# Will this change to a Trainium2 kernel pass its check?

The kernel runs 3 model parts in a row (dino, conformer, roberta) on the 8 cores of one Trainium2 chip. It is written with Tile and Bass and kept as a source tree under src/, which a build step joins into one file. The check builds it, runs it in the instruction-level simulator with the race detector on, and compares the outputs with a reference. The source before the change passes.

## The change

~~~diff
--- a/src/common/exchange.py
+++ b/src/common/exchange.py
@@ -35,9 +35,10 @@
     def __init__(self, tc, stack):
         self.tc, self.nc = tc, tc.nc
         self.stack = stack.enter_context(contextlib.ExitStack())
-        self.sems, self.leaving = {}, {}
+        self.sems, self.leaving, self.unannounced = {}, {}, {}
     def open(self, shared, sems):
         assert not any(map(any, self.leaving.values())), "sends whose sources nobody has waited for"
+        assert not self.unannounced, "sends that nobody has announced"
         assert len(set(sems)) == len(sems)
         self.stack.close()
         block = self.tc.collective(
@@ -79,6 +80,11 @@
         )
     def _arrival(self, transfer, count):
         self.cc.wait_inc(self.sems[transfer.sem], count, acquire=transfer.acquire)
+    def go_in_parts(self, transfer, last):
+        self.go(transfer, announce=False)
+        self.unannounced.setdefault(transfer.sem, []).append(transfer)
+        if last:
+            self.arrived(*self.unannounced.pop(transfer.sem))
     def arrived(self, *transfers):
         sem, acquire = self.sems[transfers[0].sem], [ap for t in transfers for ap in t.acquire]
         counts = [sum(t.counts[rank] for t in transfers) for rank in range(CORES)]
--- a/src/common/home.py
+++ b/src/common/home.py
@@ -11,10 +11,6 @@
     def transfer(self, sem, copies, part=lambda landed: landed):
         sends = lambda rank: copies(self.landed, rank)
         return Transfer(sem, sends, acquire=[part(self.landed)], sent=HOME_SENT)
-    def read(self, copies):
-        for _, rank in self.exchange.arms(ENG.SP):
-            for dst, src in copies(self.landed, rank):
-                self.nc.sync.dma_start(out=dst, in_=src)
     def store(self, *views):
         for i in range(0, len(views), 2):
             pair = views[i : i + 2]
--- a/src/conformer/mlp_1.py
+++ b/src/conformer/mlp_1.py
@@ -4,21 +4,33 @@
 from src.common.turns import of_tile, run_of
 from src.conformer.config import FIRST_TURN, D, NT, TAPS
 from src.conformer.mlp import Mlp
-from src.conformer.norm import counted, keep_warm, turn_of
+from src.conformer.norm import keep_warm, moments, turn_of
 def turn_slot(c, j, m):
     return turn_of(c, f"x{j}", m, "g_f1", "b_f1", lambda k: c.h[j][:, k, :])
 class Start:
     def __init__(self, c):
-        self.c = c
+        self.c, self.moments = c, {}
+    def _count(self, j, share):
+        shares = self.c.xs[j][:].rearrange("p (side share n) -> p share side n", side=2, share=2)
+        return self.moments[j].count(shares[:, share])
+    def count_early(self, *slots):
+        for j in slots:
+            self.moments[j] = moments(self.c)
+            self._count(j, 0)
+    def count(self, j):
+        last = self._count(j, 1)
+        self.moments[j].aggregate()
+        return last
     def normalize(self, bank):
         c = self.c
         c.prog.preload(ACTF.Sqrt)
         c.vec.make(0, bank, c.consts.ident, c.areas["parameters"])
-        m = counted(c, c.xs[0])
-        m.invert(SQRT)
-        self.own = turn_slot(c, 0, m)
+        self.counted = self.count(0)
+        self.moments[0].invert(SQRT)
+        self.own = turn_slot(c, 0, self.moments[0])
         self.own.normalize(run_of(0, FIRST_TURN[0][0]), c.xs[0][:, run_of(0, FIRST_TURN[0][0])])
     def turn(self):
+        keep_warm(self.c, 2, (self.counted,))
         tiles = range(FIRST_TURN[0][0])
         self.own.turn(tiles)
         for k in tiles:
@@ -27,12 +39,10 @@
     nc = c.nc
     with c.areas["mlp"] as c.ph:
         mlp = c.mlp = Mlp(c, "f1", c.f1up, c.f1down, "b_f1up")
-        turns, moments = {}, {}
-        def count(j):
-            moments[j] = counted(c, c.xs[j])
+        turns, count = {}, start.count
         def normed(j):
-            moments[j].invert(SQRT)
-            turns[j] = turn_slot(c, j, moments[j])
+            start.moments[j].invert(SQRT)
+            turns[j] = turn_slot(c, j, start.moments[j])
             return turns[j].normalize(slice(0, D), c.xs[j][:])
         def turned(j, act=True):
             for k in (0, 4):
--- a/src/conformer/norm.py
+++ b/src/conformer/norm.py
@@ -4,11 +4,6 @@
 from src.conformer.config import D, EPS
 def moments(c, chunks=2):
     return Moments(c.prog, c.areas["work"], chunks, EPS)
-def counted(c, x):
-    m = moments(c)
-    m.count(*(x[:, i * 512 : (i + 1) * 512] for i in range(2)))
-    m.aggregate()
-    return m
 def turn_of(c, name, m, gain, shift, dst_of, func=ACTF.Identity):
     rows = c.areas["rows"].tile([P, D], BF16, f"rows_{name}", tag="rows")
     affine = lambda k: (c.vec(gain, k), c.vec(shift, k))
--- a/src/conformer/plan.py
+++ b/src/conformer/plan.py
@@ -33,11 +33,10 @@
             other = other + bit - rank // bit % 2 * (2 * bit)
     return other % CORES
 class Conformer(Layer):
-    def __init__(self, prog, ins, out, x_home):
+    def __init__(self, prog, ins, out):
         super().__init__(prog, "conformer", AREAS, ins, out)
-        self.x_home = x_home
-        self.diagonals, self.unannounced = 0, {}
-        self.plan_loads()
+        self.diagonals = 0
+        self.xs = [self.areas["x_in"].tile([P, D], BF16, f"x_{j}") for j in range(SLOTS)]
     def plan_loads(self):
         w = lambda name, per, **how: weight(name, self.ins[name], per, **how)
         self.f1up, self.f1down, self.wk, self.wq = w("w_f1up", 1), w("w_f1down", 2), w("w_k", 2), w("w_q", 2)
@@ -61,8 +60,7 @@
         loads = [*self.vec.loads(area), rotary, self.along.load(area)]
         return [load.on(self.nc.scalar) for load in loads]
     def place(self):
-        keep, x_in = self.areas["keep"], self.areas["x_in"]
-        self.xs = [x_in.tile([P, D], BF16, f"x_{j}") for j in range(SLOTS)]
+        keep = self.areas["keep"]
         self.h = [keep.tile([P, NT, P], BF16, f"h{j}") for j in range(SLOTS)]
         self.part = {j: keep.tile([P, 2, 512], BF16, f"part{j}") for j in (1, 2, 3)}
         self.q_recv, self.k_recv, self.mix_recv = (keep.tile([P, CORES, P], BF16, f"{t}_recv") for t in ("q", "k", "mix"))
--- a/src/conformer/traffic.py
+++ b/src/conformer/traffic.py
@@ -1,7 +1,7 @@
 from src.common.exchange import Transfer
 from src.common.home import HOME_SENT
 from src.common.names import CORES, P
-from src.conformer.config import D, HALO_TILES, OUT_GROUPS, SLOTS
+from src.conformer.config import HALO_TILES, OUT_GROUPS
 _PARTS = ("p10", "p11", "p2", "p3")
 QUERY_SLOTS = (range(4, 8), range(0, 4))
 STEP_SLOTS = (4, 5, 6, 7, 3, 2, 1, 0)
@@ -20,22 +20,12 @@
 def open_late(c, next_x):
     recv = [t[:] for t in (*c.halo_recv, *c.h[1:], *c.part.values())]
     c.exchange.open([*recv, next_x[:, 1, :], c.home.landed], LATE)
-def load_x(c):
-    low, high, whole = slice(0, D // 2), slice(D // 2, D), slice(0, D)
-    parts = ((0, low), (0, high), *((j, whole) for j in range(1, SLOTS)))
-    rows = lambda core: slice(core * P, (core + 1) * P)
-    c.x_home.read(lambda landed, rank: [(c.xs[j][:, cols], landed[rows(rank ^ j), cols]) for j, cols in parts])
 def share_tokens(c):
     c.exchange.go(*(Transfer.across(f"f2_h{j}", j, (c.h[j][:], c.h[0][:]), sent="sent") for j in (1, 2, 3)))
 def send_part(c, name, j, half, src, sent):
     sem = f"{name}_p{j}{half if j == 1 else ''}"
     t = Transfer.across(sem, j, (c.part[j][:, half, :], src), sent=sent)
-    announce_last(c, sem, t, j == 1 or half == 1)
-def announce_last(c, sem, transfer, last):
-    c.exchange.go(transfer, announce=False)
-    c.unannounced.setdefault(sem, []).append(transfer)
-    if last:
-        c.exchange.arrived(*c.unannounced.pop(sem))
+    c.exchange.go_in_parts(t, j == 1 or half == 1)
 def all_to_all(c, name, dst, src):
     c.exchange.all_to_all(name, dst, src, "R p S n -> S p R n")
 def send_queries(c, src):
@@ -46,7 +36,7 @@
 def send_mix(c, s, src):
     sem = f"mix{MIX_SHARES[s]}"
     transfer = Transfer.across(sem, s, (c.mix_recv[:, s, :], src), half=True, sent="mix_sent")
-    announce_last(c, sem, transfer, s == MIX_SHARES[s])
+    c.exchange.go_in_parts(transfer, s == MIX_SHARES[s])
 def send_halo(c, g):
     recv, src, shape = c.halo_recv[g], c.edges[g], c.edges[g].shape
     zeros = c.consts.zeros[:, 0 : shape[2] * shape[3]].rearrange("p (a b) -> p a b", b=shape[3])
@@ -63,5 +53,5 @@
     to_next = Transfer.across(f"x{i}", 1, (peers, own), sent=HOME_SENT)
     home = lambda landed, rank: [(0, landed[P * rank : P * (rank + 1), lo : lo + n], own)]
     c.exchange.go(to_next)
-    announce_last(c, "out", c.home.transfer("out", home), i == len(OUT_GROUPS) - 1)
+    c.exchange.go_in_parts(c.home.transfer("out", home), i == len(OUT_GROUPS) - 1)
 
--- a/src/dino/down.py
+++ b/src/dino/down.py
@@ -16,7 +16,7 @@
     scale, residual = k.down_cols[:, 0, m : m + 1], k.x2h[:, part, m, :]
     k.nc.vector.scalar_tensor_tensor(out=y[:], in0=acc, scalar=scale, in1=residual, op0=ALU.mult, op1=ALU.add)
     return y
-def mlp_down(k, beside, ahead):
+def mlp_down(k, next_x, beside, ahead):
     with k.areas["down"] as lease, k.areas["rows_ps"] as turned_ps:
         ps = k.areas["down_ps"]
         todo = [(c, (m, part)) for c, (m0, n, part) in enumerate(OUT_CHUNKS) for m in range(m0, m0 + n)]
@@ -34,7 +34,7 @@
             turn_tiles(k.nc, to, lambda g: y[:, g * TG : (g + 1) * TG], k.consts.ident[:], range(G))
             if m == m0 + n - 1:
                 copy(k.nc, k.rows[c][:], turned[c][:, :, 0 : n * P], on_act=i != awaited)
-                hand_over(k, c)
+                hand_over(k, c, next_x)
         for i, half in halves:
             item = todo[i][1]
             if half == 0:
--- a/src/dino/traffic.py
+++ b/src/dino/traffic.py
@@ -6,12 +6,12 @@
 ATTENTION = (*(f"h{c}" for c in range(NC)), "gotA", "gotB")
 MLP = (
     "ln2_0", "ln2_1", *(f"hid{c}" for c in range(NFC)), "x2", "rows", HOME_SENT,
-    *(f"next{c}" for c, (m0, _, _) in enumerate(OUT_CHUNKS) if m0 < KN),
+    *sorted({f"next{m0}" for m0, _, _ in OUT_CHUNKS if m0 < KN}),
 )
 def open_attention(k):
     k.exchange.open([k.h[:], k.gotA[:], k.gotB[:]], ATTENTION)
-def open_mlp(k):
-    k.exchange.open([k.h2all[:], k.hid_got[:], k.x2h[:], k.home.landed], MLP)
+def open_mlp(k, next_x):
+    k.exchange.open([k.h2all[:], k.hid_got[:], k.x2h[:], k.home.landed, *(x[:] for x in next_x)], MLP)
 def to_pair(k, sem, *copies):
     k.exchange.go(Transfer.across(sem, 1, *copies))
 def exchange_heads(k):
@@ -37,20 +37,33 @@
     first, col = first_run(rank, part), output_tile(m0, rank % 2)
     runs = landed.rearrange("(s p) n -> p s n", p=TG)
     return runs[:, first : first + G, col * P : (col + n) * P]
-def readers(c, rank):
-    m0, _, part = OUT_CHUNKS[c]
-    first, middle = first_run(rank, part), NEXT_T // 2 // TG
-    of_die = (first <= middle + 1, first + G > middle)
-    return [core for core in range(CORES) if m0 < KN and of_die[core // DIE]]
-def hand_over(k, c):
-    if OUT_CHUNKS[c][0] < KN:
-        by_way = lambda rank: sorted(readers(c, rank), key=lambda to: -(to ^ rank))
-        copies = lambda landed, rank: [(to, place(c, landed, rank), k.rows[c][:]) for to in by_way(rank)]
-        k.exchange.go(k.home.transfer(f"next{c}", copies))
+def pieces(rank, part):
+    found = []
+    for g in range(G):
+        first = TG * (first_run(rank, part) + g)
+        for tile in range(NEXT_T // P):
+            lo, hi = max(first, P * tile), min(first + TG, P * (tile + 1))
+            if lo < hi:
+                found.append((tile, lo - P * tile, g, lo - first, hi - lo))
+    return found
+def hand_over(k, c, next_x):
+    m0, n, part = OUT_CHUNKS[c]
+    if m0 >= KN:
+        return
+    cols = lambda side: slice(output_tile(m0, side) * P, (output_tile(m0, side) + n) * P)
+    def sends(rank):
+        copies = []
+        for tile, row, g, at, size in pieces(rank, part):
+            first = tile // DIE * DIE
+            for core in range(first, first + DIE):
+                to, src = next_x[core ^ tile], k.rows[c][at : at + size, g, :]
+                copies.append((core, to[row : row + size, cols(rank % 2)], src))
+        return sorted(copies, key=lambda copy: copy[0] // DIE == rank // DIE)
+    acquire = [x[:, cols(side)] for x in next_x for side in range(2)]
+    k.exchange.go_in_parts(Transfer(f"next{m0}", sends, acquire, half=True, sent=HOME_SENT), part == 1)
 def send_home(k):
-    def copies(landed, rank):
-        missing = [c for c in range(len(OUT_CHUNKS)) if 0 not in readers(c, rank)]
-        return [(0, place(c, landed, rank), k.rows[c][:]) for c in missing]
+    chunks = range(len(OUT_CHUNKS))
+    copies = lambda landed, rank: [(0, place(c, landed, rank), k.rows[c][:]) for c in chunks]
     k.exchange.go(k.home.transfer("rows", copies))
     k.exchange.sent(HOME_SENT, [t[:] for t in k.rows], block=True)
 
--- a/src/schedule.py
+++ b/src/schedule.py
@@ -7,7 +7,7 @@
 from src.conformer.mlp_1 import Start, mlp_1
 from src.conformer.mlp_2 import mlp_2
 from src.conformer.plan import Conformer
-from src.conformer.traffic import load_x, open_early, open_late
+from src.conformer.traffic import open_early, open_late
 from src.dino.attention import attend
 from src.dino.down import mlp_down
 from src.dino.gate_up import rest_of_hidden
@@ -36,22 +36,24 @@
         ln1_and_qk(k)
         attend(k)
         k.place_mlp()
-        open_mlp(k)
+        self.conformer = Conformer(self.prog, self.ins[1], self.outs[1])
+        open_mlp(k, self.conformer.xs)
         oproj_ln2_gate_up(k)
         rest_of_hidden(k)
-        self.conformer = Conformer(self.prog, self.ins[1], self.outs[1], self.dino.home)
+        self.conformer.plan_loads()
         self.conformer.place()
         self.conformer.make_constants()
         self.stream.upto(self.conformer.f1up, depth=EASY)
         self.start = Start(self.conformer)
-        mlp_down(k, self.beside_down, self.start.turn)
+        mlp_down(k, self.conformer.xs, self.beside_down, self.start.turn)
     def beside_down(self, i):
-        if i == 8:
-            load_x(self.conformer)
-            self.stream.upto(self.conformer.f1down, depth=BRISK)
+        if i == 9:
+            self.start.count_early(0, 1)
         if i == 10:
+            self.start.count_early(2, 3)
             bank = self.dino.areas["down_ps"].tile([P, 1024], BF16, "vectors", tag="down")
             self.start.normalize(bank)
+            self.stream.upto(self.conformer.f1down, behind=self.start.counted, depth=BRISK)
     def run_conformer(self):
         c = self.conformer
         self.backlog.add(self.dino.home)
~~~

## Review

The diff replaces a read of x from the home buffer by direct sends into the Conformer's x tiles, and splits the LayerNorm counting into Start.count_early and Start.count. The hunk in src/conformer/mlp_1.py drops counted and calls moments per slot and count per share. What do the lines of mlp_1.py around that hunk do with the counts, the moments and the x tiles?

~~~text
$ cat -n src/conformer/mlp_1.py | sed -n '1,75p'
1	from src.common.names import ACTF, ALU, BF16, P
2	from src.common.norm import SQRT
3	from src.common.stream import BRISK
4	from src.common.turns import of_tile, run_of
5	from src.conformer.config import FIRST_TURN, D, NT, TAPS
6	from src.conformer.mlp import Mlp
7	from src.conformer.norm import counted, keep_warm, turn_of
8	def turn_slot(c, j, m):
9	    return turn_of(c, f"x{j}", m, "g_f1", "b_f1", lambda k: c.h[j][:, k, :])
10	class Start:
11	    def __init__(self, c):
12	        self.c = c
13	    def normalize(self, bank):
14	        c = self.c
15	        c.prog.preload(ACTF.Sqrt)
16	        c.vec.make(0, bank, c.consts.ident, c.areas["parameters"])
17	        m = counted(c, c.xs[0])
18	        m.invert(SQRT)
19	        self.own = turn_slot(c, 0, m)
20	        self.own.normalize(run_of(0, FIRST_TURN[0][0]), c.xs[0][:, run_of(0, FIRST_TURN[0][0])])
21	    def turn(self):
22	        tiles = range(FIRST_TURN[0][0])
23	        self.own.turn(tiles)
24	        for k in tiles:
25	            self.own.read(k, FIRST_TURN[0][1])
26	def mlp_1(c, start, beside):
27	    nc = c.nc
28	    with c.areas["mlp"] as c.ph:
29	        mlp = c.mlp = Mlp(c, "f1", c.f1up, c.f1down, "b_f1up")
30	        turns, moments = {}, {}
31	        def count(j):
32	            moments[j] = counted(c, c.xs[j])
33	        def normed(j):
34	            moments[j].invert(SQRT)
35	            turns[j] = turn_slot(c, j, moments[j])
36	            return turns[j].normalize(slice(0, D), c.xs[j][:])
37	        def turned(j, act=True):
38	            for k in (0, 4):
39	                turns[j].turn(range(k, k + 4))
40	            for k in range(NT):
41	                turns[j].read(k, act and k >= 4)
42	        own, partner = mlp.up_begin(0), mlp.up_begin(1)
43	        c.diag = c.areas["taps"].tile([P, TAPS * NT, P], BF16, "diag")
44	        def first(k):
45	            if k < 4:
46	                own.by_k(k)
47	            if k == 1:
48	                count(1)
49	            if k == 3:
50	                normed(1)
51	                c.stream.upto(c.wo_loads[-1], depth=BRISK)
52	        start.own.in_step(of_tile(c.xs[0]), FIRST_TURN, first, begun=True)
53	        turned(1)
54	        for sums, k in ((own, 4), (own, 5), (partner, 0), (partner, 1), (partner, 2)):
55	            sums.by_k(k)
56	        count(2)
57	        normed(2)
58	        for sums, k in ((own, 6), (partner, 3), (own, 7), (partner, 4)):
59	            sums.by_k(k)
60	        count(3)
61	        turned(2)
62	        partner.by_k(5, 6, 7)
63	        normed(3)
64	        c.turn_block(2)
65	        c.prog.preload(ACTF.Silu)
66	        mlp.silu(0, own)
67	        mlp.silu(1, partner)
68	        c.double_rotary()
69	        mlp.up_slot(2, lambda: turned(3, act=False))
70	        c.turn_vectors()
71	        c.along.make_half_selectors(c.areas["parameters"])
72	        nc.vector.tensor_scalar(mlp.hid[0][:], mlp.hid[0][:], 0.5, None, ALU.mult)
73	        mlp.up_slots_alone((3,))
74	        c.f1up.end()
75	        c.more_taps(30)
~~~

The lines show count, then invert and turn_slot per slot, so the old order kept few moments alive; counts 1, 2 and 3 came one at a time at lines 48, 56 and 60, and now four sets are opened before line 52. Line 2 imports SQRT from the common norm module, and line 7 imports counted from src/conformer/norm.py, which by the diff builds a Moments; that class likely stands in the common module. Which tiles does Moments take, from which pool, and what does count write and return?

~~~text
$ cat -n src/common/norm.py | sed -n '1,60p'
1	from src.common.names import ACTF, ALU, F32, I32, P
2	SQRT, POW, EXP, NEWTON = "sqrt", "pow", "exp", "newton"
3	RSQRT_MAGIC = float(0x5F1FFFF9)
4	RSQRT_C1, RSQRT_K1 = 2.38924456, 0.703952253
5	RSQRT_ALPHA = RSQRT_K1 * RSQRT_K1
6	RSQRT_SIGMA = 4.0 / (RSQRT_K1 * RSQRT_ALPHA) ** 2
7	class Moments:
8	    def __init__(self, prog, lease, chunks, eps, rows=P):
9	        self.nc, self.consts, self.lease, self.eps, self.n = prog.nc, prog.consts, lease, eps, rows
10	        self.stats = lease.tile([P, chunks, 6], F32, "stats", tag=f"stats{chunks}", bufs=2)
11	        self.chunks, self.counts = 0, []
12	    def small(self, name, dtype=F32, width=1, bufs=2):
13	        return self.lease.tile([P, width], dtype, name, bufs=bufs)[0 : self.n]
14	    def count(self, *chunks):
15	        for x in chunks:
16	            self.last = self.nc.vector.bn_stats(out=self.stats[0 : self.n, self.chunks, :], in_=x)
17	            self.chunks += 1
18	            self.counts.append(self.last)
19	        return self.last
20	    def aggregate(self):
21	        mv = self.small("mv", width=2, bufs=3)
22	        self.nc.vector.bn_aggr(out=mv, in_=self.stats[0 : self.n, 0 : self.chunks, :].rearrange("p a b -> p (a b)"))
23	        self.mean, self.var = mv[:, 0:1], mv[:, 1:2]
24	    def invert(self, how):
25	        {SQRT: self._by_sqrt, POW: self._by_pow, EXP: self._by_exp, NEWTON: self._by_newton}[how]()
26	    def finish(self, how):
27	        self.aggregate()
28	        self.invert(how)
29	        return self
30	    def root(self, var=None, scale=1.0):
31	        self.ve = self.small("ve", bufs=3)
32	        var = self.var if var is None else var
33	        self.nc.scalar.activation(self.ve, var, ACTF.Sqrt, bias=self.consts.epsilon(self.eps)[0 : self.n], scale=scale)
34	    def invert_root(self):
35	        self.rstd = self.small("rs", bufs=3)
36	        self.nc.vector.reciprocal(self.rstd, self.ve)
37	    def _by_sqrt(self):
38	        self.root()
39	        self.invert_root()
40	    def _by_exp(self):
41	        self.rstd = self.small("rs", bufs=3)
42	        self.nc.scalar.activation(self.rstd, self.var, ACTF.Ln, bias=self.consts.epsilon(self.eps)[0 : self.n])
43	        self.nc.scalar.activation(self.rstd, self.rstd, ACTF.Exp, scale=-0.5)
44	    def _by_pow(self):
45	        ve, self.rstd = self.small("ve", bufs=3), self.small("rs", bufs=3)
46	        self.nc.vector.tensor_scalar(ve, self.var, self.eps, None, ALU.add)
47	        self.nc.gpsimd.tensor_tensor(out=self.rstd, in0=ve, in1=self.consts.minus_half[0 : self.n], op=ALU.pow)
48	    def _by_newton(self):
49	        nc = self.nc
50	        v, t, w, t2 = (self.small(f"rs_{name}") for name in ("v", "t", "w", "t2"))
51	        y, y0 = self.small("rs_y"), self.small("rs_y0", I32)
52	        guess = y0.bitcast(F32)
53	        nc.vector.tensor_scalar(v, self.var, self.eps, RSQRT_SIGMA, ALU.add, ALU.mult)
54	        nc.vector.tensor_scalar(y0, v.bitcast(I32), -0.5, RSQRT_MAGIC, ALU.mult, ALU.add)
55	        nc.vector.scalar_tensor_tensor(out=t, in0=guess, scalar=guess, in1=v, op0=ALU.mult, op1=ALU.mult)
56	        nc.vector.scalar_tensor_tensor(out=w, in0=t, scalar=-RSQRT_C1, in1=guess, op0=ALU.add, op1=ALU.mult)
57	        nc.vector.scalar_tensor_tensor(out=t2, in0=w, scalar=w, in1=v, op0=ALU.mult, op1=ALU.mult)
58	        nc.vector.scalar_tensor_tensor(out=y, in0=t2, scalar=-3.0 / RSQRT_ALPHA, in1=w, op0=ALU.add, op1=ALU.mult)
59	        self.rstd = y
60	    def normalize(self, out, x):
~~~

Lines 10 and 14-23 show one stats tile per Moments, tag stats2 with bufs=2, written by each count and read by aggregate; count_early(2, 3) opens a third and fourth before slot 0 has its second count and aggregate. Other hazards: next{m0} counts that two parts can share, and x_in bytes still in use by dino when the sends land. Where is the lease's tile method, and does it pass bufs on?

~~~text
$ grep -rnE 'def tile\(|bufs=bufs|\.tile_pool|class Lease|class Area|def release|\.release\(' src
src/dino/ln2.py:16:    def tile(self, m):
src/common/norm.py:13:        return self.lease.tile([P, width], dtype, name, bufs=bufs)[0 : self.n]
src/common/arena.py:47:        return self.pool.tile(shape, dtype, name=name, tag=tag or f"{name}.{self.tags}", bufs=bufs, offset=at)
src/common/arena.py:55:class Area:
src/common/arena.py:62:class Lease:
src/common/arena.py:66:    def tile(self, shape, dtype, name, tag=None, bufs=None):
src/common/arena.py:113:    def release(self, t):
src/common/softmax.py:12:        self.small = lambda name, n=1: lease.tile([P, n], F32, f"{name}{n}", bufs=bufs)
src/roberta/start.py:22:    k.release(k.x_ps[X, g])
src/roberta/start.py:29:        k.release(ps)
src/roberta/guard.py:49:        self.k.release(self.bank)
src/roberta/guard.py:85:                k.release(t)
src/roberta/plan.py:75:    def release(self, t):
src/roberta/plan.py:76:        self.banks.release(t)
src/roberta/plan.py:86:        self.release(ps)
src/roberta/attention.py:22:        self.k.release(ps)
src/roberta/attention.py:54:        k.release(ps)
src/roberta/attention.py:66:        self.k.release(s)
src/roberta/attention.py:76:        k.release(ps)
src/roberta/attention.py:96:        k.release(st)
src/roberta/attention.py:111:        k.release(ps)
src/roberta/attention.py:124:        k.release(ps)
src/roberta/attention.py:136:        k.release(ps)
src/roberta/ffn.py:33:            k.release(ps)
src/roberta/ffn.py:43:            k.release(ps)
src/roberta/ffn.py:54:            k.release(t)
src/roberta/ffn.py:69:        k.release(ps)
~~~

The lines put Lease.tile at src/common/arena.py:66 and a pool.tile call at line 47, which passes tag and bufs on. Does the lease hand a tile of tag stats2 to a rotating pool slot, or to an own place?

~~~text
$ cat -n src/common/arena.py | sed -n '1,80p'
1	from concourse.tile import free_sbuf_bytes_per_partition
2	from src.common.names import BANK, BANKS, F32, bytes_of
3	GRAIN = 32
4	class Space:
5	    def __init__(self, size):
6	        self.free = [(0, size)]
7	    def take(self, n, high=False):
8	        gaps = reversed(self.free) if high else self.free
9	        gap = next((g for g in gaps if g[1] - g[0] >= n), None)
10	        if gap is None:
11	            return None
12	        first, end = gap
13	        at = end - n if high else first
14	        i = self.free.index(gap)
15	        self.free[i : i + 1] = [g for g in ((first, at), (at + n, end)) if g[0] < g[1]]
16	        return at
17	    def give(self, at, n):
18	        self.free = sorted([*self.free, (at, at + n)])
19	        joined = []
20	        for first, end in self.free:
21	            if joined and joined[-1][1] == first:
22	                joined[-1] = (joined[-1][0], end)
23	            else:
24	                joined.append((first, end))
25	        self.free = joined
26	class Memory:
27	    def __init__(self, pool, size, grain):
28	        self.pool, self.grain, self.space = pool, grain, Space(size)
29	        self.taken = {}
30	        self.tags = 0
31	    def grains(self, n):
32	        return -(-n // self.grain) * self.grain
33	    def take(self, n, who, high=False):
34	        n = self.grains(n)
35	        at = self.space.take(n, high)
36	        if at is None:
37	            raise MemoryError(f"{who} wants {n} bytes; free: {self.space.free}; taken:\n{self.map()}")
38	        self.taken[at] = n, who
39	        return at
40	    def give(self, at):
41	        n, _ = self.taken.pop(at)
42	        self.space.give(at, n)
43	    def map(self):
44	        return "\n".join(f"  {at:6d} {n:6d} {who}" for at, (n, who) in sorted(self.taken.items()))
45	    def place(self, at, shape, dtype, name, bufs=1, tag=None):
46	        self.tags += 1
47	        return self.pool.tile(shape, dtype, name=name, tag=tag or f"{name}.{self.tags}", bufs=bufs, offset=at)
48	class Arena:
49	    def __init__(self, tc, stack):
50	        size = free_sbuf_bytes_per_partition(tc) // GRAIN * GRAIN
51	        self.sbuf = Memory(stack.enter_context(tc.sbuf_pool(name="sbuf", bufs=1)), size, GRAIN)
52	        self.psum = Memory(stack.enter_context(tc.psum_pool(name="psum", bufs=1)), BANK * BANKS, BANK)
53	    def areas(self, layer, *areas):
54	        return {a.name: Lease(self.psum if a.banks else self.sbuf, layer, a) for a in areas}
55	class Area:
56	    def __init__(self, name, kib=0, banks=0, whole=False, bufs=1):
57	        self.name, self.banks, self.whole, self.bufs = name, banks, whole, bufs
58	        self.size = BANK * banks or 1024 * kib
59	class Ring:
60	    def __init__(self, at, size, bufs, tag):
61	        self.at, self.size, self.bufs, self.tag = at, size, bufs, tag
62	class Lease:
63	    def __init__(self, memory, layer, area):
64	        self.memory, self.area, self.name = memory, area, f"{layer} {area.name}"
65	        self.rings, self.used, self.at = {}, 0, None
66	    def tile(self, shape, dtype, name, tag=None, bufs=None):
67	        tag, bufs = tag or name, bufs or self.area.bufs
68	        if tag not in self.rings:
69	            size = self.memory.grains(bytes_of(shape, dtype))
70	            self.memory.tags += 1
71	            self.rings[tag] = Ring(self._take(size * bufs, tag), size, bufs, f"{self.name}.{tag}.{self.memory.tags}")
72	        ring = self.rings[tag]
73	        assert bytes_of(shape, dtype) <= ring.size, f"{name}: larger than the first tile of {ring.tag}"
74	        return self.memory.place(ring.at, shape, dtype, name, ring.bufs, ring.tag)
75	    def _take(self, n, tag):
76	        self.used += n
77	        if self.used > self.area.size:
78	            raise MemoryError(f"{self.name}: {self.used} bytes with {tag}, its plan says {self.area.size}")
79	        if not self.area.whole:
80	            return self.memory.take(n, f"{self.name}.{tag}")
~~~

Lines 74 and 47 show that the lease hands tag stats2 to pool.tile with the ring's bufs, so the third Moments reuses a place of the first; lines 77-78 raise an error when an area exceeds its planned size. From pool.tile at line 47, this asks where the library defines it, and how it reacts when a rotated slot is taken while the older tile is still to be used.

~~~text
$ grep -rnE 'def tile\(|release|rotat|use after|slot' lib/concourse/tile.py
(library or docs, not printed)
~~~

The hits in concourse/tile.py do not show the reaction to reuse. This follows the rotation from there into the docs: what do the pages say of a tile of a tag with bufs whose predecessor is used later?

~~~text
$ grep -rnE 'bufs.*(later|older|previous|deadlock|rotat|reuse|wait|release|live)|(stale|released|evicted|older).* tile|tile.*(released|stale|evicted)' docs
(library or docs, not printed)
~~~

The hits include docs/trainium-docs/programming-models/02-tile.md, line 48, on tiles placed with an offset as line 47 of arena.py does, but its rule on the older tile was cut short. What does the page say about when a rotated slot is freed, and what becomes of an instruction on the older tile that follows the newer tile's first write?

~~~text
$ cat -n docs/trainium-docs/programming-models/02-tile.md | sed -n '20,66p'
(library or docs, not printed)
~~~

Line 48 of 02-tile.md says that a newer tile's first write waits until the older tile on its bytes has had its last use. So the third count would wait for the first aggregate, traced later; can the scheduler reorder them? This asks how src sets the scheduling order, and where keep_warm and other users of these counts lie.

~~~text
$ grep -rnE 'manual_schedule|TileContext\(|program_order|in_order|tile_critical|priority|add_dep|\bmoments\(|Moments\(|counted\(|def keep_warm|beside\(|def upto|bn_stats' src
src/dino/down.py:51:                beside(i)
src/dino/attention.py:86:    with k.tc.tile_critical(name="attention", done=done):
src/dino/ln1.py:11:        self.norm = Moments(k.prog, lease, 3, EPS, self.n)
src/schedule.py:24:        with tc.manual_schedule():
src/common/norm.py:16:            self.last = self.nc.vector.bn_stats(out=self.stats[0 : self.n, self.chunks, :], in_=x)
src/common/stream.py:64:    def upto(self, weight, behind=None, depth=RING):
src/common/stream.py:80:        with self.tc.tile_critical(name=load.name, done={(sem, 16 * len(copies)): [load.tile]}) as section:
src/common/order.py:57:    with layer.tc.tile_critical(name=name, done=done):
src/roberta/norm.py:11:        self.moments = Moments(k.prog, k.areas["small"], 3, EPS)
src/conformer/norm.py:5:def moments(c, chunks=2):
src/conformer/norm.py:6:    return Moments(c.prog, c.areas["work"], chunks, EPS)
src/conformer/norm.py:7:def counted(c, x):
src/conformer/norm.py:8:    m = moments(c)
src/conformer/norm.py:19:        self.accs, self.moments = {}, moments(c, len(groups))
src/conformer/norm.py:38:def keep_warm(c, n, counts=()):
src/conformer/mlp_1.py:17:        m = counted(c, c.xs[0])
src/conformer/mlp_1.py:32:            moments[j] = counted(c, c.xs[j])
src/conformer/mlp_1.py:84:        beside()
src/conformer/mlp.py:47:        with c.tc.tile_critical(name=f"{self.name}_down", done=done):
src/conformer/mlp.py:54:                        beside()
src/conformer/mlp.py:66:        self.moments = moments(self.c, len(COLS))
src/conformer/mlp_2.py:18:        beside("up")
src/conformer/mlp_2.py:30:        beside("rows")
src/conformer/conv.py:81:        m = moments(c, 3)
src/conformer/attention.py:114:            beside()
~~~

src/schedule.py:24 opens manual_schedule, and bn_stats stands only at src/common/norm.py:16 in src; src/conformer/norm.py:5-6 keeps the default chunks of 2. From that hit: does manual_schedule hold each engine's instructions in traced order, so that the third count stays ahead of the first aggregate, and how do the pages treat tiles whose turns then cross?

~~~text
$ grep -rnE 'manual_schedule|Deadlock detected' docs/trainium-docs/programming-models/02-tile.md
(library or docs, not printed)
~~~

src/dino/down.py:51 is where beside(i) is called, so this read asks at which values of i the hook fires, and whether calls at i equal to 9 and 10 come in that order.

~~~text
$ cat -n src/dino/down.py | sed -n '14,60p'
14	    m, part = item
15	    y = lease.tile([P, TL], BF16, "y")
16	    scale, residual = k.down_cols[:, 0, m : m + 1], k.x2h[:, part, m, :]
17	    k.nc.vector.scalar_tensor_tensor(out=y[:], in0=acc, scalar=scale, in1=residual, op0=ALU.mult, op1=ALU.add)
18	    return y
19	def mlp_down(k, beside, ahead):
20	    with k.areas["down"] as lease, k.areas["rows_ps"] as turned_ps:
21	        ps = k.areas["down_ps"]
22	        todo = [(c, (m, part)) for c, (m0, n, part) in enumerate(OUT_CHUNKS) for m in range(m0, m0 + n)]
23	        accs, ys, turned, ready = {}, {}, {}, []
24	        halves = [(i, 0) for i in range(AHEAD)] + [(i, 1) for i in range(AHEAD)]
25	        halves += [(i, half) for i in range(AHEAD, len(todo)) for half in (0, 1)]
26	        awaited = max(i for i, (_, (m, _)) in enumerate(todo) if m < KN)
27	        def leave(i):
28	            c, (m, _) = todo[i]
29	            m0, n, _ = OUT_CHUNKS[c]
30	            if m == m0:
31	                turned[c] = turned_ps.tile([TG, G, 512], BF16, "turned")
32	            to = lambda g: turned[c][:, g, (m - m0) * P : (m - m0 + 1) * P]
33	            y = ys.pop(i)
34	            turn_tiles(k.nc, to, lambda g: y[:, g * TG : (g + 1) * TG], k.consts.ident[:], range(G))
35	            if m == m0 + n - 1:
36	                copy(k.nc, k.rows[c][:], turned[c][:, :, 0 : n * P], on_act=i != awaited)
37	                hand_over(k, c)
38	        for i, half in halves:
39	            item = todo[i][1]
40	            if half == 0:
41	                accs[i] = ps.tile([P, 512], F32, "down")[:, 0:TL]
42	            at = FT // 2 if ready == [awaited] else FT
43	            down(k, item, accs[i], half, range(at))
44	            if ready:
45	                leave(ready.pop(0))
46	            if at < FT:
47	                down(k, item, accs[i], half, range(at, FT))
48	            if half == 1:
49	                ys[i] = finish_tile(k, item, accs.pop(i), lease)
50	                ready.append(i)
51	                beside(i)
52	        ps.end()
53	        ahead()
54	        leave(ready.pop(0))
55	    send_home(k)
56	    k.w_down.end()
57	    k.areas["mlp"].end()
58	    k.areas["keep"].end()
~~~

Line 206 of 02-tile.md, on manual_schedule regions, says that the compile stops when an instruction needs a pool slot and nothing but a later instruction of the same engine frees it, and line 51 of down.py fires the hook once per finished tile, in rising i. From src/schedule.py:24: does the manual region pass engines, or hold every engine, and does it enclose the run of mlp_down and of the slots that the change opens?

~~~text
$ cat -n src/schedule.py | sed -n '14,74p'
14	from src.dino.ln2 import oproj_ln2_gate_up
15	from src.dino.plan import Dino
16	from src.dino.start import ln1_and_qk
17	from src.dino.traffic import open_attention, open_mlp
18	from src.roberta.plan import Roberta
19	from src.roberta.stages import layers
20	from src.roberta.start import prepare
21	def run(tc, ins, outs):
22	    with contextlib.ExitStack() as stack:
23	        schedule = Schedule(Program(tc, stack), ins, outs)
24	        with tc.manual_schedule():
25	            schedule.run_dino()
26	            schedule.run_conformer()
27	            schedule.run_roberta()
28	class Schedule:
29	    def __init__(self, prog, ins, outs):
30	        self.prog, self.ins, self.outs = prog, ins, outs
31	        self.stream, self.backlog = prog.stream, prog.backlog
32	    def run_dino(self):
33	        k = self.dino = Dino(self.prog, self.ins[0], self.outs[0])
34	        k.place_attention()
35	        open_attention(k)
36	        ln1_and_qk(k)
37	        attend(k)
38	        k.place_mlp()
39	        open_mlp(k)
40	        oproj_ln2_gate_up(k)
41	        rest_of_hidden(k)
42	        self.conformer = Conformer(self.prog, self.ins[1], self.outs[1], self.dino.home)
43	        self.conformer.place()
44	        self.conformer.make_constants()
45	        self.stream.upto(self.conformer.f1up, depth=EASY)
46	        self.start = Start(self.conformer)
47	        mlp_down(k, self.beside_down, self.start.turn)
48	    def beside_down(self, i):
49	        if i == 8:
50	            load_x(self.conformer)
51	            self.stream.upto(self.conformer.f1down, depth=BRISK)
52	        if i == 10:
53	            bank = self.dino.areas["down_ps"].tile([P, 1024], BF16, "vectors", tag="down")
54	            self.start.normalize(bank)
55	    def run_conformer(self):
56	        c = self.conformer
57	        self.backlog.add(self.dino.home)
58	        open_early(c)
59	        mlp_1(c, self.start, lambda: self.backlog.run(3))
60	        attention(c, lambda: self.backlog.run(2))
61	        self.roberta = Roberta(self.prog, self.ins[2], self.outs[2])
62	        open_late(c, self.roberta.x_in)
63	        convolution(c)
64	        mlp_2(c, self.roberta.x_in, self.beside_mlp_2)
65	        self.backlog.add(c.home)
66	    def beside_mlp_2(self, what):
67	        if what == "up":
68	            self.stream.upto(self.roberta.w[0, "w_v"], depth=BRISK)
69	            prepare(self.roberta)
70	        elif what == "rows":
71	            self.stream.upto(self.roberta.w[0, "w_up"], depth=STEADY)
72	    def run_roberta(self):
73	        layers(self.roberta, self.backlog.run)
~~~

Line 24 of schedule.py opens manual_schedule without engines around run_dino, so each engine keeps the written order there. The hook does count_early(0, 1), then count_early(2, 3), then normalize. One risk would end the build earlier: count now hands bn_stats at src/common/norm.py:16 a share of two side runs. Does the library's bn_stats refuse such an input?

~~~text
$ grep -rnE 'bn_stats.*(shape|free|dim|elem|in_|contig|512|stride)|def bn_stats|BN_STATS_FMAX' lib/concourse
(library or docs, not printed)
~~~

The hits, bass_primitives_rust.pyi lines 635 and 649 and dve_rust.pyi lines 29-30, show a size limit but no check of a two-run input, so that point stays open. The written order of the counts against the two stats places is decided by lines that were read. Does the run on the changed kernel stop there?

## Verdict

1. The change opens four Moments ahead of need: slots 0 and 1 at i == 9, slots 2 and 3 at i == 10, before Start.normalize. Each gets its first count at once.
2. src/common/norm.py:10 takes a stats tile of tag stats2 with bufs=2. src/conformer/norm.py:5-6 keeps the default of 2 chunks in the work area, and arena.py:66-74 and 47 pass both bufs and tag to pool.tile. The change raises neither.
3. Before, counted did both counts and aggregate in a row (mlp_1.py:17 and 32), so a stats tile had its last use before the next was opened.
4. Now the third stats tile takes the place of the first. Its first bn_stats waits for the last use of the first tile (02-tile.md:48). That use, bn_aggr of slot 0 at norm.py:22, is written later, in normalize. The fourth likewise waits for slot 1, aggregated only in mlp_1.
5. bn_stats and bn_aggr both run on nc.vector. schedule.py:24 opens manual_schedule without engines around run_dino, run_conformer and run_roberta, so they keep the written order (02-tile.md:184). Line 206 there says such an order stops the compile as a deadlock.
6. Open, weighed lower: the x tiles' earlier place against dino's memory, the next{m0} counts over two parts, and the shape of bn_stats' input. An error in these could show earlier, but nothing read makes one fire. The crossing of stats slots decides.

Forecast: deadlock.

## The check

~~~text
tile_stack_dino_conformer_roberta_b.py: 48 modules, 3576 lines
E   concourse.bass_interp.DeadlockException: Deadlock detected!
E   Tile stats_11851 (needed by I-11852, InstBNStats from src/common/norm.py:16) is waiting for a slot of tag 'conformer work.stats2.363' of pool 'sbuf' (bufs=2); all of that tag's slots are held by stats_11809, stats_11811.
E   If the tiles on a line above must be live at the same time, raise bufs= for their tag or give some of them another tag.
E   If tiles on the same bytes must be live at the same time, give one of them other bytes, for example with offset= or a larger ring window.
Core 0 deadlocked waiting for tile slot stats_11851 (space=SB, bytes=8192, tag=Some("conformer work.stats2.363_sbuf_95")) in I-11852
(cores stuck: [0]; every core's waits and its program are in check.log)
1 failed
~~~

## Finding the cause

The message names the stats tag of the conformer work area with bufs=2 and two holders, which answers that the run of the build stops there. A larger bufs takes more of the work area, and arena.py:77 refuses more than the plan's size. Where does plan.py state the size of the work area, and is it whole?

~~~text
$ cat -n src/conformer/plan.py | sed -n '1,75p'
1	import concourse.bass as bass
2	from src.common.arena import Area
3	from src.common.constants import ones_at
4	from src.common.names import ALU, BF16, CORES, F32, P
5	from src.common.program import Layer
6	from src.common.stream import Load, Weight, fill, weight
7	from src.common.vectors import ColumnBlocks, RowVectors
8	from src.conformer.config import D, EPS, HALO, HALO_TILES, NT, SLOTS, TAPS
9	from src.conformer.traffic import STEP_SLOTS
10	AREAS = (
11	    Area("parameters", 9, whole=True),
12	    Area("keep", 31, whole=True),
13	    Area("x_in", 8),
14	    Area("work", 1, whole=True),
15	    Area("rows", 4, bufs=2),
16	    Area("taps", 18),
17	    Area("mlp", 20),
18	    Area("attention", 38),
19	    Area("conv", 9),
20	    Area("singles", banks=4, bufs=4),
21	    Area("doubles", banks=4, bufs=2),
22	)
23	ALONG_FREE = ("b_f1down", "b_v", "b_o", "b_pw2", "b_f2down")
24	VECTOR_BLOCKS = (
25	    ("g_f1", "b_f1"),
26	    ("b_q", "b_k", "g_a", "b_a", "g_c", "b_c", "b_pw1", "g_dw", "b_dw"),
27	    ("b_f1up", "g_f2", "b_f2", "b_f2up", "taps"),
28	)
29	def xor(rank, s):
30	    other = rank + CORES
31	    for bit in (1, 2, 4):
32	        if s & bit:
33	            other = other + bit - rank // bit % 2 * (2 * bit)
34	    return other % CORES
35	class Conformer(Layer):
36	    def __init__(self, prog, ins, out):
37	        super().__init__(prog, "conformer", AREAS, ins, out)
38	        self.diagonals = 0
39	        self.xs = [self.areas["x_in"].tile([P, D], BF16, f"x_{j}") for j in range(SLOTS)]
40	    def plan_loads(self):
41	        w = lambda name, per, **how: weight(name, self.ins[name], per, **how)
42	        self.f1up, self.f1down, self.wk, self.wq = w("w_f1up", 1), w("w_f1down", 2), w("w_k", 2), w("w_q", 2)
43	        self.wv, self.wp1, self.wp2, self.f2up, self.f2down = (
44	            w("w_v", 2), w("w_pw1", 1, pieces=2), w("w_pw2", 2), w("w_f2up", 1), w("w_f2down", 2)
45	        )
46	        head = lambda s: self.ins["w_o"][bass.ds(xor(self.prog.rank, s) * P, P), :]
47	        slots = [Load(f"w_o{s}", [P, 1, D], lambda t, s=s: [(t[:, 0], head(s))]) for s in range(CORES)]
48	        self.wo = Weight("w_o", slots, 1)
49	        spread = lambda name: lambda t: [(t[:], self.ins[name][:].partition_broadcast(P))]
50	        self.out_rows = {name: Load(name, [P, D], spread(name)) for name in ("g_out", "b_out")}
51	        slots = self.wo_loads = [slots[s] for s in STEP_SLOTS]
52	        late = (*slots, self.wp1, self.wp2, self.f2up, self.f2down, *self.out_rows.values())
53	        self.stream.plan(*self._vectors(), self.f1up, self.f1down, self.wk, self.wq, self.wv, *late)
54	    def _vectors(self):
55	        ins, area = self.ins, self.areas["parameters"]
56	        self.vec = ColumnBlocks(self.nc, ins, *((names, P) for names in VECTOR_BLOCKS))
57	        self.along = RowVectors(self.nc, {n: ins[n] for n in ALONG_FREE})
58	        rot = self.rot_in = area.tile([P, 2, 64], BF16, "rot_in")
59	        rotary = fill("rotary", rot, *((rot[:, i, :], ins[n][:, :]) for i, n in enumerate(("cos", "sin"))))
60	        loads = [*self.vec.loads(area), rotary, self.along.load(area)]
61	        return [load.on(self.nc.scalar) for load in loads]
62	    def place(self):
63	        keep = self.areas["keep"]
64	        self.h = [keep.tile([P, NT, P], BF16, f"h{j}") for j in range(SLOTS)]
65	        self.part = {j: keep.tile([P, 2, 512], BF16, f"part{j}") for j in (1, 2, 3)}
66	        self.q_recv, self.k_recv, self.mix_recv = (keep.tile([P, CORES, P], BF16, f"{t}_recv") for t in ("q", "k", "mix"))
67	        self.v_recv = keep.tile([P, CORES, P + 2], BF16, "v_recv")
68	        self.x = keep.tile([P, D], F32, "x")
69	        self.pre = keep.tile([P, D], F32, "pre")
70	        sides = lambda name: [keep.tile([P, 2, b - a, HALO], BF16, f"{name}{a}") for a, b in HALO_TILES]
71	        self.halo_recv, self.edges = sides("halo_recv"), sides("edge")
72	    def acc(self, name, dtype=F32):
73	        return self.areas["singles"].tile([P, 512 if dtype == F32 else 1024], dtype, name, tag="single")
74	    def acc2(self, name):
75	        return self.areas["doubles"].tile([P, 1024], F32, name, tag="double")
~~~

The message shows one stats tile of the work area waiting while two others hold the slots. This asks which other tiles are taken from the conformer's work area, so that the bytes that a larger ring needs can be set against the plan's size.

~~~text
$ grep -rnE 'areas\["work"\]|moments\(' src/conformer
src/conformer/norm.py:5:def moments(c, chunks=2):
src/conformer/norm.py:6:    return Moments(c.prog, c.areas["work"], chunks, EPS)
src/conformer/norm.py:14:        self.accs, self.moments = {}, moments(c, len(groups))
src/conformer/mlp_1.py:18:            self.moments[j] = moments(self.c)
src/conformer/mlp.py:66:        self.moments = moments(self.c, len(COLS))
src/conformer/guard.py:54:            soft = RowSoftmax(nc, c.areas["work"], *(t[:] for t in s), scale=Q_SCALE)
src/conformer/conv.py:81:        m = moments(c, 3)
src/conformer/attention.py:32:        inverse = self.c.areas["work"].tile([P, 1], F32, "inverse", bufs=2)
~~~

The lines answer that work is 1 KiB, whole, and list tiles of work taken in mlp_1, norm, mlp, guard, conv and attention. This asks which invert modes and sizes of COLS, groups and out groups the conformer uses, so that the sum can be made against 1024 bytes.

~~~text
$ grep -rnE 'small\(|bufs=|COLS =|OUT_GROUPS =|COLS\b|invert\(|finish\(|root\(|NEWTON|POW|groups|EXP\b' src/conformer
src/conformer/norm.py:12:    def __init__(self, c, lhs_of, w_of, bias, groups, bank_of):
src/conformer/norm.py:13:        self.c, self.lhs_of, self.w_of, self.bias, self.groups, self.bank_of = c, lhs_of, w_of, bias, groups, bank_of
src/conformer/norm.py:14:        self.accs, self.moments = {}, moments(c, len(groups))
src/conformer/norm.py:15:    def begin(self, *groups):
src/conformer/norm.py:17:        for i in groups:
src/conformer/norm.py:18:            lo, n = self.groups[i]
src/conformer/norm.py:21:        for i in groups:
src/conformer/norm.py:22:            lo, n = self.groups[i]
src/conformer/norm.py:25:        lo, n = self.groups[i]
src/conformer/norm.py:30:    def save(self, *groups):
src/conformer/norm.py:31:        cols = [slice(lo, lo + n) for lo, n in self.groups]
src/conformer/norm.py:32:        return [self.c.nc.scalar.copy(self.c.x[:, cols[i]], self.accs[i]) for i in groups]
src/conformer/config.py:12:COLS = ((0, 512), (512, 256), (768, 256))
src/conformer/config.py:13:OUT_GROUPS = tuple((lo, 256) for lo in range(0, D, 256))
src/conformer/mlp_1.py:29:        self.moments[0].invert(SQRT)
src/conformer/mlp_1.py:44:            start.moments[j].invert(SQRT)
src/conformer/mlp_1.py:91:        c.m = mlp.moments.finish(SQRT)
src/conformer/mlp.py:7:COLS = ((0, 512), (512, 320), (832, 192))
src/conformer/mlp.py:32:        groups = [group(j, sums, m) for j, sums in self.hidden_of(slots, accs) for m in (0, 4)]
src/conformer/mlp.py:34:        fill_and_empty(c, f"{self.name}_up", groups, 4, read, [*accs, c.vec.block_of(self.bias).cols])
src/conformer/mlp.py:66:        self.moments = moments(self.c, len(COLS))
src/conformer/mlp.py:67:        for i, (_, n) in enumerate(COLS):
src/conformer/mlp.py:74:        for (lo, n), acc in zip(COLS, self.own_accs()):
src/conformer/mlp.py:85:                add_rows(nc, accs[i], c.consts.half_ident[:], self.part(j, *COLS[i]), last=j == 1)
src/conformer/mlp.py:86:        def save(*groups):
src/conformer/mlp.py:87:            for i in groups:
src/conformer/mlp.py:88:                lo, n = COLS[i]
src/conformer/mlp.py:90:        for i, (lo, n) in enumerate(COLS):
src/conformer/project.py:12:        first, before, raw = into or (heads, 0, c.ph.tile([P, 4, P], BF16, f"{self.tag}raw{heads}", tag="raw", bufs=5))
src/conformer/project.py:21:        a, b = (c.ph.tile([P, 4, P], BF16, f"{self.tag}{t}{heads}", tag=f"rot{t}", bufs=2)[:, 0:n, :] for t in "ab")
src/conformer/guard.py:61:            soft.invert()
src/conformer/mlp_2.py:38:    m.root()
src/conformer/mlp_2.py:41:        t = c.ph.tile([P, n], F32, "fin", bufs=2)
src/conformer/mlp_2.py:44:            m.invert_root()
src/conformer/plan.py:15:    Area("rows", 4, bufs=2),
src/conformer/plan.py:20:    Area("singles", banks=4, bufs=4),
src/conformer/plan.py:21:    Area("doubles", banks=4, bufs=2),
src/conformer/conv.py:3:from src.common.norm import POW, SQRT
src/conformer/conv.py:7:from src.conformer.config import COLS, CONV_TURN, HALO, HALO_TILES, NT, PLAIN_TURN, TAPS
src/conformer/conv.py:19:    th = c.ph.tile([P, 2, P], F32, f"th{q}", tag="th", bufs=2)
(49 lines in all)
~~~

This asks which small tiles, of what width and with what bufs, src/common/softmax.py takes from the lease passed at src/conformer/guard.py:54, since these lie in the same work area of 1 KiB.

~~~text
$ grep -rnE . src/common/softmax.py
1:from src.common.names import ACTF, ALU, AXIS, F32, P, spread_inner
2:def minus_max(nc, out, scores):
3:    return nc.vector.tensor_reduce(out=out, in_=scores, axis=AXIS.X, op=ALU.max, negate=True)
4:def divide(nc, out, acc, inverse, safe=None):
5:    inverse = spread_inner(inverse, acc.shape[2])
6:    if safe is None:
7:        return nc.vector.tensor_tensor(out=out, in0=acc, in1=inverse, op=ALU.mult)
8:    return nc.vector.scalar_tensor_tensor(out=out, in0=acc, scalar=safe, in1=inverse, op0=ALU.mult, op1=ALU.mult)
9:class RowSoftmax:
10:    def __init__(self, nc, lease, *scores, scale=1.0, bufs=1):
11:        self.nc, self.scores, self.scale = nc, scores, scale
12:        self.small = lambda name, n=1: lease.tile([P, n], F32, f"{name}{n}", bufs=bufs)
13:    def find_max(self):
14:        n = len(self.scores)
15:        low, self.shift = self.small("low", n), self.small("shift")
16:        for i, part in enumerate(self.scores):
17:            minus_max(self.nc, low[:, i : i + 1], part)
18:        self.nc.vector.tensor_reduce(out=self.shift[:], in_=low[:], axis=AXIS.X, op=ALU.min)
19:        self.nc.vector.tensor_scalar_mul(self.shift[:], self.shift[:], self.scale)
20:    def exp(self, *outs):
21:        self.total = self.small("tot", len(outs))
22:        for i, (out, part) in enumerate(zip(outs, self.scores)):
23:            to = self.total[:, i : i + 1]
24:            self.nc.scalar.activation(out, part, ACTF.Exp, bias=self.shift[:], scale=self.scale, accum_out=to)
25:    def invert(self):
26:        self.inverse = self.small("inv")
27:        self.nc.vector.reduce_sum(out=self.inverse[:], in_=self.total[:], axis=AXIS.X)
28:        self.nc.vector.reciprocal(self.inverse[:], self.inverse[:])
~~~

The lines give groups from norm.py:14 without a size, invert modes of SQRT and an import of POW, and four softmax tiles with bufs=1. A stats tile of four groups would add a ring to the work area. This asks which groups the callers of norm.py:12 pass, and whether any NEWTON tile enters it.

~~~text
$ grep -rnE 'OUT_GROUPS|, COLS|COLS\)|NEWTON|finish\(|POW\b|norm import' src/conformer
src/conformer/norm.py:2:from src.common.norm import Moments
src/conformer/traffic.py:4:from src.conformer.config import HALO_TILES, OUT_GROUPS
src/conformer/traffic.py:15:    "sent", HOME_SENT, *(f"x{i}" for i in range(len(OUT_GROUPS))), "out",
src/conformer/traffic.py:51:    lo, n = OUT_GROUPS[i]
src/conformer/traffic.py:56:    c.exchange.go_in_parts(c.home.transfer("out", home), i == len(OUT_GROUPS) - 1)
src/conformer/config.py:13:OUT_GROUPS = tuple((lo, 256) for lo in range(0, D, 256))
src/conformer/mlp_1.py:2:from src.common.norm import SQRT
src/conformer/mlp_1.py:7:from src.conformer.norm import keep_warm, moments, turn_of
src/conformer/mlp_1.py:91:        c.m = mlp.moments.finish(SQRT)
src/conformer/mlp.py:5:from src.conformer.norm import moments
src/conformer/mlp.py:66:        self.moments = moments(self.c, len(COLS))
src/conformer/mlp.py:67:        for i, (_, n) in enumerate(COLS):
src/conformer/mlp.py:90:        for i, (lo, n) in enumerate(COLS):
src/conformer/mlp_2.py:4:from src.conformer.config import OUT_GROUPS, SHARED_TURN
src/conformer/mlp_2.py:6:from src.conformer.norm import keep_warm, turn_of
src/conformer/mlp_2.py:39:    for i, (lo, n) in enumerate(OUT_GROUPS):
src/conformer/conv.py:3:from src.common.norm import POW, SQRT
src/conformer/conv.py:8:from src.conformer.norm import ResidualSums, keep_warm, moments, turn_of
src/conformer/conv.py:71:        back = ResidualSums(c, lambda k: vT[:, k, :], c.wp2, "b_pw2", COLS, bank_of)
src/conformer/conv.py:83:        m.finish(POW)
src/conformer/conv.py:106:    c.m = back.moments.finish(SQRT)
src/conformer/attention.py:3:from src.common.norm import SQRT
src/conformer/attention.py:8:from src.conformer.norm import ResidualSums, keep_warm, turn_of
src/conformer/attention.py:50:    sums = ResidualSums(c, lambda s: c.mix_recv[:, s, :], c.wo, "b_o", COLS, bank_of)
src/conformer/attention.py:117:        c.m = sums.moments.finish(SQRT)
~~~

This read of the changed start file asks for the exact lines on which count_early opens each Moments, and in which order count, aggregate and invert follow.

~~~text
$ cat -n src/conformer/mlp_1.py | sed -n '8,87p'
8	def turn_slot(c, j, m):
9	    return turn_of(c, f"x{j}", m, "g_f1", "b_f1", lambda k: c.h[j][:, k, :])
10	class Start:
11	    def __init__(self, c):
12	        self.c, self.moments = c, {}
13	    def _count(self, j, share):
14	        shares = self.c.xs[j][:].rearrange("p (side share n) -> p share side n", side=2, share=2)
15	        return self.moments[j].count(shares[:, share])
16	    def count_early(self, *slots):
17	        for j in slots:
18	            self.moments[j] = moments(self.c)
19	            self._count(j, 0)
20	    def count(self, j):
21	        last = self._count(j, 1)
22	        self.moments[j].aggregate()
23	        return last
24	    def normalize(self, bank):
25	        c = self.c
26	        c.prog.preload(ACTF.Sqrt)
27	        c.vec.make(0, bank, c.consts.ident, c.areas["parameters"])
28	        self.counted = self.count(0)
29	        self.moments[0].invert(SQRT)
30	        self.own = turn_slot(c, 0, self.moments[0])
31	        self.own.normalize(run_of(0, FIRST_TURN[0][0]), c.xs[0][:, run_of(0, FIRST_TURN[0][0])])
32	    def turn(self):
33	        keep_warm(self.c, 2, (self.counted,))
34	        tiles = range(FIRST_TURN[0][0])
35	        self.own.turn(tiles)
36	        for k in tiles:
37	            self.own.read(k, FIRST_TURN[0][1])
38	def mlp_1(c, start, beside):
39	    nc = c.nc
40	    with c.areas["mlp"] as c.ph:
41	        mlp = c.mlp = Mlp(c, "f1", c.f1up, c.f1down, "b_f1up")
42	        turns, count = {}, start.count
43	        def normed(j):
44	            start.moments[j].invert(SQRT)
45	            turns[j] = turn_slot(c, j, start.moments[j])
46	            return turns[j].normalize(slice(0, D), c.xs[j][:])
47	        def turned(j, act=True):
48	            for k in (0, 4):
49	                turns[j].turn(range(k, k + 4))
50	            for k in range(NT):
51	                turns[j].read(k, act and k >= 4)
52	        own, partner = mlp.up_begin(0), mlp.up_begin(1)
53	        c.diag = c.areas["taps"].tile([P, TAPS * NT, P], BF16, "diag")
54	        def first(k):
55	            if k < 4:
56	                own.by_k(k)
57	            if k == 1:
58	                count(1)
59	            if k == 3:
60	                normed(1)
61	                c.stream.upto(c.wo_loads[-1], depth=BRISK)
62	        start.own.in_step(of_tile(c.xs[0]), FIRST_TURN, first, begun=True)
63	        turned(1)
64	        for sums, k in ((own, 4), (own, 5), (partner, 0), (partner, 1), (partner, 2)):
65	            sums.by_k(k)
66	        count(2)
67	        normed(2)
68	        for sums, k in ((own, 6), (partner, 3), (own, 7), (partner, 4)):
69	            sums.by_k(k)
70	        count(3)
71	        turned(2)
72	        partner.by_k(5, 6, 7)
73	        normed(3)
74	        c.turn_block(2)
75	        c.prog.preload(ACTF.Silu)
76	        mlp.silu(0, own)
77	        mlp.silu(1, partner)
78	        c.double_rotary()
79	        mlp.up_slot(2, lambda: turned(3, act=False))
80	        c.turn_vectors()
81	        c.along.make_half_selectors(c.areas["parameters"])
82	        nc.vector.tensor_scalar(mlp.hid[0][:], mlp.hid[0][:], 0.5, None, ALU.mult)
83	        mlp.up_slots_alone((3,))
84	        c.f1up.end()
85	        c.more_taps(30)
86	        mlp.down_others("p_sent", lambda: c.more_taps(21))
87	        c.prog.preload(ACTF.Sqrt)
~~~

The common Moments takes its stats with a fixed bufs=2, as printed before. This read asks for the exact lines of the conformer's moments helper and of its caller in the same file, which the patch might touch, and shows keep_warm, which the change now calls with a count.

~~~text
$ cat -n src/conformer/norm.py | sed -n '1,50p'
1	from src.common.names import ACTF, ALU, BF16, P
2	from src.common.norm import Moments
3	from src.common.turns import Turn
4	from src.conformer.config import D, EPS
5	def moments(c, chunks=2):
6	    return Moments(c.prog, c.areas["work"], chunks, EPS)
7	def turn_of(c, name, m, gain, shift, dst_of, func=ACTF.Identity):
8	    rows = c.areas["rows"].tile([P, D], BF16, f"rows_{name}", tag="rows")
9	    affine = lambda k: (c.vec(gain, k), c.vec(shift, k))
10	    return Turn(c.prog, rows, m, lambda n: c.acc(f"turned_{name}", BF16), dst_of, affine, func=func)
11	class ResidualSums:
12	    def __init__(self, c, lhs_of, w_of, bias, groups, bank_of):
13	        self.c, self.lhs_of, self.w_of, self.bias, self.groups, self.bank_of = c, lhs_of, w_of, bias, groups, bank_of
14	        self.accs, self.moments = {}, moments(c, len(groups))
15	    def begin(self, *groups):
16	        c = self.c
17	        for i in groups:
18	            lo, n = self.groups[i]
19	            self.accs[i] = self.bank_of(i)[:, 0:n]
20	            c.along.spread(self.bias, self.accs[i], lo, last=True)
21	        for i in groups:
22	            lo, n = self.groups[i]
23	            c.nc.vector.tensor_tensor(out=self.accs[i], in0=self.accs[i], in1=c.x[:, lo : lo + n], op=ALU.add)
24	    def mm(self, i, k, last=False):
25	        lo, n = self.groups[i]
26	        how = dict(start=False, stop=last, skip_group_check=True)
27	        return self.c.nc.tensor.matmul(self.accs[i], self.lhs_of(k), self.w_of(k, lo, n), **how)
28	    def count(self, i):
29	        return self.moments.count(self.accs[i])
30	    def save(self, *groups):
31	        cols = [slice(lo, lo + n) for lo, n in self.groups]
32	        return [self.c.nc.scalar.copy(self.c.x[:, cols[i]], self.accs[i]) for i in groups]
33	def keep_warm(c, n, counts=()):
34	    acc = c.acc("warm")[:]
35	    c.prog.warm(n, acc)
36	    for count in counts:
37	        c.prog.warm(2, acc, count)
~~~

The lines show three-entry groups for each ResidualSums, so tag stats3 serves conv, mlp and attention, and stats2 serves Start with four live tiles. The sum so far still lacks any small tile that normalize takes. Which further tiles does src/common/norm.py take from the lease after line 60, to be added to the 1 KiB?

~~~text
$ cat -n src/common/norm.py | sed -n '7,85p'
7	class Moments:
8	    def __init__(self, prog, lease, chunks, eps, rows=P):
9	        self.nc, self.consts, self.lease, self.eps, self.n = prog.nc, prog.consts, lease, eps, rows
10	        self.stats = lease.tile([P, chunks, 6], F32, "stats", tag=f"stats{chunks}", bufs=2)
11	        self.chunks, self.counts = 0, []
12	    def small(self, name, dtype=F32, width=1, bufs=2):
13	        return self.lease.tile([P, width], dtype, name, bufs=bufs)[0 : self.n]
14	    def count(self, *chunks):
15	        for x in chunks:
16	            self.last = self.nc.vector.bn_stats(out=self.stats[0 : self.n, self.chunks, :], in_=x)
17	            self.chunks += 1
18	            self.counts.append(self.last)
19	        return self.last
20	    def aggregate(self):
21	        mv = self.small("mv", width=2, bufs=3)
22	        self.nc.vector.bn_aggr(out=mv, in_=self.stats[0 : self.n, 0 : self.chunks, :].rearrange("p a b -> p (a b)"))
23	        self.mean, self.var = mv[:, 0:1], mv[:, 1:2]
24	    def invert(self, how):
25	        {SQRT: self._by_sqrt, POW: self._by_pow, EXP: self._by_exp, NEWTON: self._by_newton}[how]()
26	    def finish(self, how):
27	        self.aggregate()
28	        self.invert(how)
29	        return self
30	    def root(self, var=None, scale=1.0):
31	        self.ve = self.small("ve", bufs=3)
32	        var = self.var if var is None else var
33	        self.nc.scalar.activation(self.ve, var, ACTF.Sqrt, bias=self.consts.epsilon(self.eps)[0 : self.n], scale=scale)
34	    def invert_root(self):
35	        self.rstd = self.small("rs", bufs=3)
36	        self.nc.vector.reciprocal(self.rstd, self.ve)
37	    def _by_sqrt(self):
38	        self.root()
39	        self.invert_root()
40	    def _by_exp(self):
41	        self.rstd = self.small("rs", bufs=3)
42	        self.nc.scalar.activation(self.rstd, self.var, ACTF.Ln, bias=self.consts.epsilon(self.eps)[0 : self.n])
43	        self.nc.scalar.activation(self.rstd, self.rstd, ACTF.Exp, scale=-0.5)
44	    def _by_pow(self):
45	        ve, self.rstd = self.small("ve", bufs=3), self.small("rs", bufs=3)
46	        self.nc.vector.tensor_scalar(ve, self.var, self.eps, None, ALU.add)
47	        self.nc.gpsimd.tensor_tensor(out=self.rstd, in0=ve, in1=self.consts.minus_half[0 : self.n], op=ALU.pow)
48	    def _by_newton(self):
49	        nc = self.nc
50	        v, t, w, t2 = (self.small(f"rs_{name}") for name in ("v", "t", "w", "t2"))
51	        y, y0 = self.small("rs_y"), self.small("rs_y0", I32)
52	        guess = y0.bitcast(F32)
53	        nc.vector.tensor_scalar(v, self.var, self.eps, RSQRT_SIGMA, ALU.add, ALU.mult)
54	        nc.vector.tensor_scalar(y0, v.bitcast(I32), -0.5, RSQRT_MAGIC, ALU.mult, ALU.add)
55	        nc.vector.scalar_tensor_tensor(out=t, in0=guess, scalar=guess, in1=v, op0=ALU.mult, op1=ALU.mult)
56	        nc.vector.scalar_tensor_tensor(out=w, in0=t, scalar=-RSQRT_C1, in1=guess, op0=ALU.add, op1=ALU.mult)
57	        nc.vector.scalar_tensor_tensor(out=t2, in0=w, scalar=w, in1=v, op0=ALU.mult, op1=ALU.mult)
58	        nc.vector.scalar_tensor_tensor(out=y, in0=t2, scalar=-3.0 / RSQRT_ALPHA, in1=w, op0=ALU.add, op1=ALU.mult)
59	        self.rstd = y
60	    def normalize(self, out, x):
61	        return self.nc.vector.tensor_scalar(out, x, self.mean, self.rstd, ALU.subtract, ALU.mult)
62	    def scale_centred(self, out, x, gain):
63	        return self.nc.vector.scalar_tensor_tensor(out, x, self.mean, gain, op0=ALU.subtract, op1=ALU.mult)
64	    def finish_scaled(self, out, scaled, shift):
65	        return self.nc.vector.scalar_tensor_tensor(out, scaled, self.rstd, shift, op0=ALU.mult, op1=ALU.add)
~~~

This asks whether other code in src takes small tiles from a Moments or constructs one with positional arguments, since a new keyword on Moments must not shift an argument.

~~~text
$ grep -rnE '\.small\(|Moments\(|\.lease\b' src
src/dino/start.py:25:        self.k, self.lease, self.turn_ps, self.qk_ps, self.sq = k, lease, turn_ps, qk_ps, sq
src/dino/start.py:43:        self.chunks = [Chunk(k, c, self.lease, self.turn_ps) for c in range(NC)]
src/dino/ln1.py:11:        self.norm = Moments(k.prog, lease, 3, EPS, self.n)
src/common/norm.py:9:        self.nc, self.consts, self.lease, self.eps, self.n = prog.nc, prog.consts, lease, eps, rows
src/common/norm.py:13:        return self.lease.tile([P, width], dtype, name, bufs=bufs)[0 : self.n]
src/common/norm.py:21:        mv = self.small("mv", width=2, bufs=3)
src/common/norm.py:31:        self.ve = self.small("ve", bufs=3)
src/common/norm.py:35:        self.rstd = self.small("rs", bufs=3)
src/common/norm.py:41:        self.rstd = self.small("rs", bufs=3)
src/common/norm.py:45:        ve, self.rstd = self.small("ve", bufs=3), self.small("rs", bufs=3)
src/common/norm.py:50:        v, t, w, t2 = (self.small(f"rs_{name}") for name in ("v", "t", "w", "t2"))
src/common/norm.py:51:        y, y0 = self.small("rs_y"), self.small("rs_y0", I32)
src/common/constants.py:4:        self.nc, self.lease = nc, lease
src/common/constants.py:7:        t = self.lease.tile(shape, dtype, name)
src/common/constants.py:28:            t = self.lease.tile([P, 1], F32, f"eps{len(self.eps)}")
src/common/softmax.py:15:        low, self.shift = self.small("low", n), self.small("shift")
src/common/softmax.py:21:        self.total = self.small("tot", len(outs))
src/common/softmax.py:26:        self.inverse = self.small("inv")
src/roberta/norm.py:11:        self.moments = Moments(k.prog, k.areas["small"], 3, EPS)
src/conformer/norm.py:6:    return Moments(c.prog, c.areas["work"], chunks, EPS)
~~~

The printed greps over src show Moments built with 3 chunks in dino and roberta, and with 2 chunks through the conformer's helper in mlp_1.py alone; so tag stats2 belongs to Start. Four places for it bring the printed work tiles to 256 + 192 + 288 + 128 + 64 = 928 of 1024 bytes. Does the build get past the slot wait with that number?

The message names a stats tile of tag stats2 in the conformer's work area that waits for one of two slots, both held by earlier stats tiles. Start.count_early opens one Moments per slot (mlp_1.py:18): 0 and 1 at i == 9, then 2 and 3 at i == 10. That makes four live stats tiles, while src/common/norm.py:10 gives the tag bufs=2. The third tile's bn_stats needs the place of slot 0, which bn_aggr frees only in Start.count(0), written later on the same vector queue under manual_schedule. Slot 3 likewise needs slot 1's aggregate, in mlp_1. The call of count_early(2, 3) ahead of normalize in src/schedule.py sets it off.

~~~diff
--- a/src/common/norm.py
+++ b/src/common/norm.py
@@ -7,7 +7,7 @@
 class Moments:
     def __init__(self, prog, lease, chunks, eps, rows=P):
         self.nc, self.consts, self.lease, self.eps, self.n = prog.nc, prog.consts, lease, eps, rows
-        self.stats = lease.tile([P, chunks, 6], F32, "stats", tag=f"stats{chunks}", bufs=2)
+        self.stats = lease.tile([P, chunks, 6], F32, "stats", tag=f"stats{chunks}", bufs=4 if chunks == 2 else 2)
         self.chunks, self.counts = 0, []
     def small(self, name, dtype=F32, width=1, bufs=2):
         return self.lease.tile([P, width], dtype, name, bufs=bufs)[0 : self.n]
~~~

The four stats tiles get a place each, so the build likely passes the slot wait, and the printed tiles of the work area sum to 928 of 1024 bytes. The run then likely passes.

~~~text
tile_stack_dino_conformer_roberta_b.py: 48 modules, 3576 lines
Relative error of output 0 in the simulator: 2.994e-03
Relative error of output 1 in the simulator: 4.661e-03
Relative error of output 2 in the simulator: 7.072e-03
1 passed
~~~

## Why

Start.count_early in src/conformer/mlp_1.py opens one stats tile per slot, 0 and 1 at i == 9, 2 and 3 at i == 10, while src/common/norm.py:10 gave tag stats2 two places. The third tile's bn_stats is written before the bn_aggr of slot 0, in Start.normalize, and of slot 1, in mlp_1; all are on nc.vector under manual_schedule. The build stopped with a deadlock that names a bn_stats, its waiting stats tile, bufs=2 and two holders. With only bufs raised to four for two-chunk stats, the check passed; three places were not tried. For two-chunk stats, two places held while each set was aggregated before the next was opened, two failed when a third set's count was written before the first set's aggregate, and four held for four open sets.

Read before the verdict: src/conformer/mlp_1.py:1-75, src/common/norm.py:1-60, src/common/arena.py:1-80, docs/trainium-docs/programming-models/02-tile.md:20-66, src/dino/down.py:14-60, src/schedule.py:14-74.
